# Will this change to a Trainium2 kernel pass its check?

The kernel runs 4 model parts in a row (deberta, fastc, griffin, zamba) on the 8 cores of one Trainium2 chip. It is written with Tile and Bass and kept as a source tree under src/, which a build step joins into one file. The check builds it, runs it in the instruction-level simulator with the race detector on, and compares the outputs with a reference. The source before the change passes.

## The change

~~~diff
--- a/src/common/norms.py
+++ b/src/common/norms.py
@@ -1,6 +1,8 @@
+from src.common import warm
 from src.common.arena import Span
 from src.common.kit import ALU, F32
 CHUNK = 512
+WARM_BANK, WARM = 3, 7
 def spans(first, last):
     return [Span("ln_stats", 48, first, last, copies=2), Span("ln_mv", 8, first, last, copies=2), Span("ln_rstd", 4, first, last, copies=2)]
 def rstd_of(k, var, n, eps, scale=1.0):
@@ -9,6 +11,7 @@
     nc.gpsimd.tensor_tensor(out=r[:n], in0=r[:n], in1=k["neghalf"][:n], op=ALU.pow)
     return r[:n]
 def layer_stats(k, x, eps):
+    warm.keep(k, WARM_BANK, WARM)
     n, width = x.shape
     pieces = -(-width // CHUNK)
     step = width // pieces
--- a/src/deberta/attention.py
+++ b/src/deberta/attention.py
@@ -1,4 +1,4 @@
-from src.common import softmax
+from src.common import softmax, warm
 from src.common.arena import Banks
 from src.common.kit import ALU, BF, F32
 from src.deberta import qkv
@@ -28,4 +28,6 @@
     units = [unit(h, qt, turned[h % 2]) for h in range(HPC) for qt in range(PER_HEAD)]
     softmax.run(k, units, Banks(k, [0, 2], 2), Banks(k, [4, 5]), jobs, 2)
     k.window.post(0, out[:].rearrange("p h u q -> p h (u q)"), rearrange="R p h (S t) -> S p h R t")
+    k.stream.after("d_mix", k["d_mixr"][0:1, 0, 0, 0:16])
+    warm.keep(k, 3, 10)
 
--- a/src/deberta/plan.py
+++ b/src/deberta/plan.py
@@ -1,7 +1,7 @@
 from src.common import norms, softmax, vectors
 from src.common.arena import Span
 from src.common.columns import Columns, row, rows_of
-from src.common.stream import Load
+from src.common.stream import Gate, Load
 from src.deberta.config import D, FF, HPC, KD, KF, OWN, Q, TOKENS, WID
 GAINS = {"ga": "g_a", "gm": "g_m", "bm": "b_m"}
 ROWS = {"bo": "b_o", "ba": "b_a", "bdown": "b_down"}
@@ -36,5 +36,5 @@
         Load("d_wo", [128, 8, D], [((every, slice(0, 4)), wo[0:128]), ((slice(0, 64), slice(4, 8)), wo[128:192])]),
     ]
     out += [Load(f"d_up{i}", [128, KD, 1024], [((every, every, every), up[:, :, i * 1024 : (i + 1) * 1024])]) for i in range(FF // 1024)]
-    return out + [Load(f"d_down{i}", [128, 8, D], [((every, every, every), down[:, i * 8 : (i + 1) * 8, :])]) for i in range(KF // 8)]
+    return out + [Gate("d_mix")] + [Load(f"d_down{i}", [128, 8, D], [((every, every, every), down[:, i * 8 : (i + 1) * 8, :])]) for i in range(KF // 8)]
 
--- a/src/fastc/attention.py
+++ b/src/fastc/attention.py
@@ -1,4 +1,4 @@
-from src.common import softmax
+from src.common import softmax, warm
 from src.common.arena import Banks
 from src.common.kit import ALU, BF, F32
 from src.fastc.config import EDGE, OWN, WIN
@@ -24,4 +24,6 @@
                      ((slice(0, 7), right), (slice(1, 8), slice(0, EDGE))), ((7, right), (0, slice(0, EDGE)))):
         nc.gpsimd.tensor_copy(out=out[(slice(None), *dst)], in_=out[(slice(None), *src)])
     k.window.post(0, out[:].rearrange("p s t -> p (s t)"), rearrange="R p (S t) -> S p R t")
+    k.stream.after("f_mix", k["f_mixr"][0:1, 0, 0:16])
+    warm.keep(k, 3, 8)
 
--- a/src/fastc/plan.py
+++ b/src/fastc/plan.py
@@ -1,7 +1,7 @@
 from src.common import norms, softmax, vectors
 from src.common.arena import Span
 from src.common.columns import Columns, row, rows_of
-from src.common.stream import Load
+from src.common.stream import Gate, Load
 from src.fastc.config import D, FF, HD, KD, KF, OWN, TAPS, TOKENS, WIN
 GAINS = {"gout": "g_out", "bout": "b_out"}
 ROWS = {"bf1": "b_f1down", "bo": "b_o", "bpw2": "b_pw2", "bf2": "b_f2down"}
@@ -51,5 +51,5 @@
         c += ap.shape[2]
     wo = ins["fastc_w_o"].rearrange("(h e) n -> e h n", e=HD)
     mid = [Load("f_qkv", [128, KD, c], pieces), whole("f_wo", [64, 8, D], wo), whole("f_pw1", [128, KD, 1024], tiles("w_pw1")), whole("f_pw2", [128, KD, D], tiles("w_pw2"))]
-    return ffn(1) + mid + ffn(2)
+    return ffn(1) + mid + [Gate("f_hall")] + ffn(2) + [Gate("f_mix")]
 
--- a/src/fastc/qkv.py
+++ b/src/fastc/qkv.py
@@ -1,4 +1,4 @@
-from src.common import norms
+from src.common import norms, warm
 from src.common.arena import Banks
 from src.common.kit import ALU, F32, ds
 from src.common.matmul import accumulate
@@ -46,6 +46,8 @@
     k.stream.release("f_qkv")
 def run(k):
     gather(k)
+    k.stream.after("f_hall", k["f_hall"][0:1, 0, 0:16])
+    warm.keep(k, 3, 18)
     edges(k)
     project(k)
 
--- a/src/griffin/inproj.py
+++ b/src/griffin/inproj.py
@@ -1,4 +1,4 @@
-from src.common import norms
+from src.common import norms, warm
 from src.common.arena import Banks
 from src.common.kit import AF, ALU, F32
 from src.common.matmul import accumulate
@@ -18,10 +18,12 @@
     banks = Banks(k, [4, 5])
     norms.turn(k, banks, yn[:], KB, lambda f, ps: nc.vector.tensor_copy(out=ynT[:, f, :], in_=ps))
     k.window.post(0, ynT[:], repeat="R p k t -> S p k (R t)")
+    k.stream.after("g_h", k["g_h"][0:1, 0, 0:16])
     norms.turn(k, banks, y1[:], KB, lambda f, ps: nc.vector.tensor_copy(out=y1T[:, 0, f, :], in_=ps))
     nc.vector.tensor_copy(out=y1T[:, 1], in_=y1T[:, 0])
     k.window.post(1, y1T[:].rearrange("p c f t -> p (c f) t"), rearrange="R p S t -> S p (R t)")
     k.window.deliver(y1[:])
+    warm.keep(k, 3, 16)
 def prepare(k):
     k.t["g_us"] = [k.sb("g_u", [128, TOKENS + PAD]) for _ in range(2)]
     for t in k["g_us"]:
--- a/src/zamba/plan.py
+++ b/src/zamba/plan.py
@@ -2,7 +2,7 @@
 from src.common.arena import Span
 from src.common.columns import Columns, row, rows_of
 from src.common.kit import ds
-from src.common.stream import Load
+from src.common.stream import Gate, Load
 from src.zamba.config import CH, COLS, FT, HEADS, INNER, KB, PAD, STATE, TAPS, TILES, TOKENS
 ROW = TOKENS * 2
 CHUNK = 256
@@ -36,6 +36,7 @@
     z, u, wo, group = tiles("w_z"), tiles("w_u"), tiles("w_o"), (k.rank("sync") // 4) * STATE
     out = [chunk(f"z_z{i}", [((every,) * 3, z[:, :, i * CHUNK : (i + 1) * CHUNK])]) for i in range(2)]
     out += [chunk(f"z_v{i}", [((every,) * 3, u[:, :, ds(k.rank("sync") * CH + i * CHUNK, CHUNK)])]) for i in range(2)]
+    out.append(Gate("g_h"))
     out.append(chunk("z_pg", [((every, every, slice(i * STATE, (i + 1) * STATE)), u[:, :, ds(group + INNER + 2 * i * STATE, STATE)]) for i in range(2)]))
     out.append(Load("z_dtw", [128, 2 * KB, HEADS], [((every,) * 3, tiles("w_dt"))]))
     return out + [Load(f"z_wo{i}", [128, HEADS, 1024], [((every,) * 3, wo[:, :, i * 1024 : (i + 1) * 1024])]) for i in range(2)]
~~~

## Review

The diff adds Gate entries to three load plans, stream.after calls in four places and warm.keep calls in norms.py and elsewhere. This look starts from those names in the diff: where are Gate, stream.after and warm.keep defined and which places in src/ already use them?

~~~text
$ grep -rnE 'Gate|stream\.after|warm|def after' src
src/schedule.py:2:from src.common import consts, export, mlp, warm
src/schedule.py:122:        spans = consts.spans(STAGES[0], STAGES[-1]) + warm.spans(STAGES[0], STAGES[-1]) + mlp.spans("d.mlp", "f.ffn2") + d_plan.spans() + f_plan.spans() + g_plan.spans() + z_plan.spans()
src/schedule.py:127:        warm.build(k)
src/common/stream.py:6:class Gate:
src/common/stream.py:34:            if isinstance(load, Gate):
src/common/stream.py:49:    def after(self, name, arrived):
src/common/stream.py:50:        if isinstance(self.loads[self.begun], Gate) and self.loads[self.begun].name == name:
src/common/stream.py:56:            self.loads = [x for x in self.loads if not (isinstance(x, Gate) and x.name == name)]
~~~

The grep placed Gate at src/common/stream.py line 6, its handling at line 34 and after at lines 49 to 56; no existing line constructs a Gate or calls after. Read from that result: how does a Gate hold back loads, and what does after do when the Gate is not yet, or already, reached?

~~~text
$ cat -n src/common/stream.py | sed -n '1,80p'
1	from src.common.kit import BF
2	RING_BYTES = 96 * 1024
3	SEMAPHORES = 14
4	PIECE_BYTES = 2048
5	DMA_DONE = 16
6	class Gate:
7	    def __init__(self, name):
8	        self.name = name
9	class Load:
10	    def __init__(self, name, shape, pieces):
11	        self.name, self.shape, self.nbytes = name, shape, 2
12	        for d in shape[1:]:
13	            self.nbytes *= d
14	        self.pieces = [p for piece in pieces for p in split(*piece)]
15	def split(where, src):
16	    tiles = src.shape[1]
17	    step = max(1, PIECE_BYTES // (2 * src.shape[2]))
18	    first = where[1].start or 0
19	    for lo in range(0, tiles, step):
20	        hi = min(tiles, lo + step)
21	        yield (where[0], slice(first + lo, first + hi), *where[2:]), src[:, lo:hi, :]
22	class Stream:
23	    def __init__(self, kit, loads, base=0):
24	        self.kit, self.base, self.loads, self.tiles = kit, base, loads, {}
25	        self.sems = [kit.tc.alloc_semaphore(f"ring{i}") for i in range(SEMAPHORES)]
26	        self.held, self.head, self.begun, self.turn = [], 0, 0, 0
27	    def room(self, nbytes):
28	        off = self.head if self.head + nbytes <= RING_BYTES else 0
29	        clear = all(off + nbytes <= o or o + n <= off for _, o, n in self.held)
30	        return off if clear and len(self.held) < SEMAPHORES else None
31	    def issue(self, count=1):
32	        k = self.kit
33	        for load in self.loads[self.begun : self.begun + count]:
34	            if isinstance(load, Gate):
35	                return
36	            off = self.room(load.nbytes)
37	            if off is None:
38	                return
39	            sem = self.sems[self.turn % SEMAPHORES]
40	            self.turn += 1
41	            tile = k.arena.at("w_" + load.name, self.base + off, load.shape, BF)
42	            with k.tc.tile_critical(name="load_" + load.name, done={(sem, DMA_DONE * len(load.pieces)): [tile]}):
43	                for where, src in load.pieces:
44	                    k.nc.sync.dma_start(out=tile[where], in_=src).then_inc(sem, DMA_DONE)
45	            self.tiles[load.name] = tile
46	            self.held.append((load.name, off, load.nbytes))
47	            self.head = off + -(-load.nbytes // 32) * 32
48	            self.begun += 1
49	    def after(self, name, arrived):
50	        if isinstance(self.loads[self.begun], Gate) and self.loads[self.begun].name == name:
51	            tick = self.kit.sb("tick", [1, 16], arrived.dtype)
52	            self.kit.nc.sync.dma_start(out=tick[:, : arrived.shape[-1]], in_=arrived)
53	            self.begun += 1
54	            self.issue(len(self.loads))
55	        else:
56	            self.loads = [x for x in self.loads if not (isinstance(x, Gate) and x.name == name)]
57	    def get(self, name):
58	        return self.tiles[name]
59	    def release(self, *names):
60	        for name in names:
61	            assert any(h[0] == name for h in self.held), name
62	            self.held = [h for h in self.held if h[0] != name]
63	        self.issue(len(self.loads))
~~~

Lines 31 to 56 of stream.py showed that issue stops at a Gate, and that after either allocates tick with sb, queues its DMA on nc.sync and issues, or deletes a Gate not reached. From the grep hits at schedule.py lines 122 and 127: in what order do the stages run, and how are spans and the stream set up?

~~~text
$ cat -n src/schedule.py | sed -n '1,80p'
1	from contextlib import ExitStack
2	from src.common import consts, export, mlp, warm
3	from src.common.arena import Arena
4	from src.common.kit import ALU, Kit, ds
5	from src.common.stream import RING_BYTES, Stream
6	from src.deberta import attention as d_attention
7	from src.deberta import inputs as d_inputs
8	from src.deberta import mlp as d_mlp
9	from src.deberta import output as d_output
10	from src.deberta import plan as d_plan
11	from src.deberta import qkv as d_qkv
12	from src.deberta.config import STAGES as D_STAGES
13	from src.fastc import attention as f_attention
14	from src.fastc import conv as f_conv
15	from src.fastc import ffn as f_ffn
16	from src.fastc import inputs as f_inputs
17	from src.fastc import output as f_output
18	from src.fastc import plan as f_plan
19	from src.fastc import qkv as f_qkv
20	from src.fastc import tail as f_tail
21	from src.fastc.config import STAGES as F_STAGES
22	from src.griffin import channels as g_channels
23	from src.griffin import inproj as g_inproj
24	from src.griffin import inputs as g_inputs
25	from src.griffin import mlp as g_mlp
26	from src.griffin import output as g_output
27	from src.griffin import plan as g_plan
28	from src.griffin import recurrent as g_recurrent
29	from src.griffin.config import STAGES as G_STAGES
30	from src.zamba import inproj as z_inproj
31	from src.zamba import inputs as z_inputs
32	from src.zamba import output as z_output
33	from src.zamba import plan as z_plan
34	from src.zamba import ssd as z_ssd
35	from src.zamba.config import STAGES as Z_STAGES
36	STAGES = D_STAGES + F_STAGES + G_STAGES + Z_STAGES
37	def load_inputs(k):
38	    d_inputs.load(k)
39	    f_inputs.load(k)
40	    g_inputs.load(k)
41	    z_inputs.load(k)
42	    z_inputs.patterns(k)
43	def deberta(k):
44	    d_inputs.turn_x(k)
45	    d_qkv.first(k)
46	    d_attention.run(k)
47	    d_output.run(k)
48	    d_mlp.run(k, lambda: f_inputs.build(k))
49	def build_later_layers(k):
50	    g_inputs.build(k)
51	    z_inputs.build(k)
52	def fastc(k):
53	    y0 = export.rows(k, 0, 96, 768)
54	    f_qkv.expect(k, y0)
55	    f_ffn.first(k, lambda: build_later_layers(k))
56	    f_qkv.run(k)
57	    f_attention.run(k)
58	    export.store(k, 0, y0)
59	    f_output.run(k)
60	    f_conv.run(k)
61	    g_inputs.fold_weights(k)
62	    f_ffn.second(k, lambda: k.idle(4))
63	    y1 = export.rows(k, 1, 96, 512)
64	    g_inproj.expect(k, y1)
65	    f_tail.run(k)
66	    return y1
67	def griffin(k, y1):
68	    z_inputs.fold_weights(k)
69	    g_inproj.gather(k)
70	    g_inproj.prepare(k)
71	    k.idle(5)
72	    u, parts = [], []
73	    for half in range(2):
74	        u.append(g_channels.expect(k, "g_uall"))
75	        parts.append(g_inproj.project(k, half))
76	        k.idle(4)
77	    export.store(k, 1, y1)
78	    ts = []
79	    for half in range(2):
80	        ts.append(g_channels.expect(k, "g_tall"))
~~~

The same stream.py lines leave open where tick is placed and whether a span names it. The grep hits at schedule.py lines 122 and 127 point to the build: which spans reach the arena, and when is warm.build called relative to the stream?

~~~text
$ cat -n src/schedule.py | sed -n '81,160p'
81	        g_recurrent.scan(k, half, g_recurrent.gates(k, u[half]), *parts[half])
82	        k.idle(5)
83	    k.stream.release("g_ri")
84	    ahead = []
85	    for half in range(2):
86	        ahead.append(g_output.expect(k))
87	        g_output.project(k, half, ts[half])
88	        k.idle(4)
89	    k.stream.release("g_wo")
90	    got = g_mlp.expect(k)
91	    g_mlp.down(k, g_mlp.hidden(k, *ahead[0]))
92	    return got, ahead[1]
93	def zamba(k, got, ahead):
94	    y2, y3 = export.columns(k, 2, 4, 128), export.columns(k, 3, 2, 256)
95	    z_inproj.expect(k)
96	    hid = g_mlp.hidden(k, *ahead)
97	    k.stream.release("g_gu")
98	    g_mlp.finish(k, 0, got)
99	    z_inproj.gather(k)
100	    got = g_mlp.expect(k)
101	    g_mlp.down(k, hid)
102	    k.stream.release("g_down")
103	    z_inproj.norm_factor(k)
104	    k.idle(99)
105	    z_inproj.project(k)
106	    z_inproj.residual(k)
107	    z_inproj.convolution(k)
108	    z_output.expect(k, y2)
109	    z_ssd.run(k)
110	    z_output.squares(k)
111	    g_mlp.finish(k, 1, got)
112	    z_output.project(k)
113	    k.window.deliver(g_mlp.rows(k)[:])
114	    export.store(k, 2, y2)
115	    k.open(root=y3)
116	    k.window.deliver(z_output.finish(k)[:]).close()
117	    export.store(k, 3, y3)
118	def run(tc, ins, outs):
119	    k = Kit(tc, ins, outs)
120	    k.add, k.ds = ALU.add, ds
121	    with ExitStack() as stack:
122	        spans = consts.spans(STAGES[0], STAGES[-1]) + warm.spans(STAGES[0], STAGES[-1]) + mlp.spans("d.mlp", "f.ffn2") + d_plan.spans() + f_plan.spans() + g_plan.spans() + z_plan.spans()
123	        k.arena = Arena(tc, stack, spans, STAGES, RING_BYTES)
124	        k.stream = Stream(k, d_plan.loads(k.ins) + f_plan.loads(k.ins) + g_plan.loads(k.ins) + z_plan.loads(k))
125	        stack.enter_context(tc.manual_schedule())
126	        consts.build(k)
127	        warm.build(k)
128	        load_inputs(k)
129	        deberta(k)
130	        zamba(k, *griffin(k, fastc(k)))
~~~

schedule.py lines 37 to 130 gave the stage order and one stream over four plans, but no tick span by name. From the diff's arrival tiles and tick: where are d_mixr, f_hall, f_mixr, g_h, window.post and warm's spans defined, and does any span name tick or any further line use nc.sync?

~~~text
$ grep -rnE 'd_mixr|f_hall|f_mixr|"g_h"|tick|nc\.sync|window\.|def (post|keep|deliver|expect|open|sb|at|idle)\b' src
src/griffin/output.py:5:def expect(k):
src/griffin/output.py:17:    k.window.post(0, x1g[:], repeat="R p t -> S p R t")
src/griffin/output.py:18:    k.window.post(1, rms.own_squares(k, "g", 7, [x1[:, here]])[:], repeat="R p t -> S (R p) t")
src/griffin/inproj.py:8:def expect(k, root):
src/griffin/inproj.py:9:    k.open(k.sb("g_h", [128, KB, 768])[:], k.sb("g_x", [128, 768])[:], root=root)
src/griffin/inproj.py:20:    k.window.post(0, ynT[:], repeat="R p k t -> S p k (R t)")
src/griffin/inproj.py:23:    k.window.post(1, y1T[:].rearrange("p c f t -> p (c f) t"), rearrange="R p S t -> S p (R t)")
src/griffin/inproj.py:24:    k.window.deliver(y1[:])
src/griffin/inproj.py:30:    nc, cols, wf, h, u = k.nc, k["g_cols_"], k["g_wf"], k["g_h"], k["g_us"]
src/griffin/mlp.py:7:def expect(k):
src/griffin/mlp.py:39:    k.window.post(0, part[:], rearrange="R p S t -> S p R t")
src/griffin/plan.py:12:        s("g_h", KB * 768 * 2, "f.ffn2", "g.proj"), s("g_x", 768 * 2, "f.ffn2", "g.out"),
src/griffin/channels.py:2:def expect(k, name):
src/griffin/channels.py:7:    k.window.post(0, tile[:], repeat="R p t -> S p R t")
src/griffin/channels.py:9:    k.window.post(1, tile[:EXT], repeat="R (g p) t -> S (R p) g t", sizes={"p": PART})
src/deberta/output.py:12:    halves = k["d_mixr"][:].rearrange("p h (g u) t -> p h g (u t)", u=2)
src/deberta/inputs.py:20:        nc.sync.dma_start(out=xs[:, a : a + 2, :], in_=rows[:, a : a + 2, :])
src/deberta/plan.py:15:        Span("d_mix", 4 * Q * 2, "d.attn", "d.out"), Span("d_mixr", 16 * OWN * 2, "d.attn", "d.out"), Span("d_mixo", 8 * OWN * 2, "d.out", "d.out"),
src/deberta/attention.py:11:    k.open(k.sb("d_mixr", [128, 2, 8, OWN])[:])
src/deberta/attention.py:30:    k.window.post(0, out[:].rearrange("p h u q -> p h (u q)"), rearrange="R p h (S t) -> S p h R t")
src/schedule.py:113:    k.window.deliver(g_mlp.rows(k)[:])
src/schedule.py:116:    k.window.deliver(z_output.finish(k)[:]).close()
src/common/warm.py:8:def keep(k, bank, count):
src/common/kit.py:17:    def sb(self, name, shape, dtype=BF):
src/common/kit.py:25:    def idle(self, count):
src/common/kit.py:28:    def open(self, *dsts, root=None):
src/common/kit.py:30:            self.window.close()
src/common/arena.py:39:    def sb(self, name, shape, dtype):
src/common/arena.py:44:    def at(self, name, off, shape, dtype):
src/common/export.py:11:    k.nc.sync.dma_start(out=k.outs[index][:, :], in_=part.buf, cond=k.rank("sync") < 1)
src/common/stream.py:44:                    k.nc.sync.dma_start(out=tile[where], in_=src).then_inc(sem, DMA_DONE)
src/common/stream.py:51:            tick = self.kit.sb("tick", [1, 16], arrived.dtype)
src/common/stream.py:52:            self.kit.nc.sync.dma_start(out=tick[:, : arrived.shape[-1]], in_=arrived)
src/common/consts.py:5:    return [Span("ident", 256, first, last), Span("ident32", 512, first, last), Span("ones", 256, first, last), Span("neghalf", 4, first, last), Span("ones8", 512, first, last), Span("tick", 64, first, last, copies=2)] + [Span(f"eps{e}", 4, first, last) for e in EPS]
src/common/columns.py:29:    def at(self, key, i=0, part=slice(None)):
src/common/bundle.py:4:        self.kit, self.name, self.queue, self.moves = kit, name, queue or kit.nc.sync, []
src/common/exchange.py:23:    def post(self, i, src, **pattern):
src/common/exchange.py:28:    def deliver(self, src):
src/fastc/output.py:5:    ps, w, got = k.ps(0, [128, D], F32), k.stream.get("f_wo"), k["f_mixr"]
src/fastc/plan.py:14:        s("f_hall", KD * TOKENS * 2, "f.ffn1", "f.qkv"), s("f_edge", D * 4, "f.ffn1", "f.out"),
(54 lines in all)
~~~

The grep showed a tick span of 64 bytes with two copies in consts.py line 5, and gave arena.py line 39 for sb. Following sb from stream.py line 51: how does the arena place a name, rotate copies, and decide which bytes other live tiles, including the ring, may share?

~~~text
$ cat -n src/common/arena.py | sed -n '1,75p'
1	from concourse import bass
2	SBUF_BYTES = 192 * 1024
3	BANK_BYTES = 2048
4	BANKS = 8
5	ALIGN = 32
6	class Span:
7	    def __init__(self, name, nbytes, first, last=None, copies=1):
8	        self.name, self.first, self.last, self.copies = name, first, last or first, copies
9	        self.nbytes = -(-nbytes // ALIGN) * ALIGN
10	def lay_out(spans, stages, base):
11	    at = {s: i for i, s in enumerate(stages)}
12	    named = {}
13	    for s in spans:
14	        one = named.setdefault(s.name, (s.nbytes, s.copies, []))
15	        assert one[:2] == (s.nbytes, s.copies) and at[s.first] <= at[s.last], s.name
16	        one[2].append((at[s.first], at[s.last]))
17	    placed, plan = [], {}
18	    def weight(item):
19	        _, (nbytes, copies, lives) = item
20	        return -sum(b - a for a, b in lives), -nbytes * copies
21	    for name, (nbytes, copies, lives) in sorted(named.items(), key=weight):
22	        size = nbytes * copies
23	        busy = sorted((o, o + n) for o, n, other in placed if any(x <= b and a <= y for a, b in lives for x, y in other))
24	        off = base
25	        for lo, hi in busy:
26	            if off + size <= lo:
27	                break
28	            off = max(off, hi)
29	        assert off + size <= SBUF_BYTES, f"{name}: {off + size} bytes of {SBUF_BYTES}"
30	        placed.append((off, size, lives))
31	        plan[name] = (off, nbytes, copies)
32	    return plan
33	class Arena:
34	    def __init__(self, tc, stack, spans, stages, base):
35	        self.plan = lay_out(spans, stages, base)
36	        self.turn = {}
37	        self.sbuf = stack.enter_context(tc.tile_pool(name="arena", bufs=1))
38	        self.psum = stack.enter_context(tc.tile_pool(name="banks", bufs=1, space=bass.MemoryType.PSUM))
39	    def sb(self, name, shape, dtype):
40	        off, nbytes, copies = self.plan[name]
41	        i = self.turn.get(name, 0)
42	        self.turn[name] = i + 1
43	        return self.sbuf.tile(shape, dtype, name=f"{name}_{i}", tag=f"{name}_{i}", offset=off + nbytes * (i % copies))
44	    def at(self, name, off, shape, dtype):
45	        return self.sbuf.tile(shape, dtype, name=name, tag=name, offset=off)
46	    def ps(self, bank, shape, dtype):
47	        i = self.turn["bank"] = self.turn.get("bank", 0) + 1
48	        return self.psum.tile(shape, dtype, name=f"ps{i}", tag=f"ps{i}", offset=bank * BANK_BYTES)
49	class Banks:
50	    def __init__(self, kit, banks, width=1):
51	        self.kit, self.banks, self.width, self.i = kit, banks, width, 0
52	    def take(self, shape, dtype):
53	        bank = self.banks[self.i % len(self.banks)]
54	        self.i += 1
55	        return self.kit.ps(bank, shape, dtype)
~~~

The same grep gave exchange.py lines 23 and 28 for post and deliver, and kit.py line 28 for open. Following window.post in the diff's hunks: when is the arrival tile written, what increments and waits order it, and what can a read of that tile before the window closes wait on?

~~~text
$ cat -n src/common/exchange.py | sed -n '1,60p'
1	from concourse import mybir
2	from concourse.libnrt import PhysicalAddress, get_dma_mask_from_physical, logical_to_physical_core_id
3	CORES = 8
4	GROUPS = [list(range(CORES))]
5	ROOT_ENGINES = 4
6	def route_to_root(arm):
7	    rank = arm.logical % CORES
8	    root = logical_to_physical_core_id(arm.logical - rank, arm.node_id_4, trn_type="TRN2")
9	    free = get_dma_mask_from_physical(arm.pa.phys, root)
10	    usable = [e for e in range(16) if free >> e & 1]
11	    first = rank * ROOT_ENGINES
12	    mask = sum(1 << usable[(first + i) % len(usable)] for i in range(ROOT_ENGINES))
13	    return rank, PhysicalAddress.from_phys(root), mask
14	class Part:
15	    def __init__(self, buf, place, src=None):
16	        self.buf, self.place, self.src = buf, place, src
17	class Window:
18	    def __init__(self, kit, dsts, root=None):
19	        self.kit, self.dsts, self.root = kit, dsts, root
20	        outs = dsts + ([root.buf] if root else [])
21	        self.block = kit.tc.collective(replica_groups=GROUPS, shared_outs=outs, sems=len(outs))
22	        self.cc = self.block.__enter__()
23	    def post(self, i, src, **pattern):
24	        cc, dst = self.cc, self.dsts[i]
25	        inc = cc.remote_dma_broadcast_einops(dst, src, remote_sem=cc.sems[i], **pattern)
26	        cc.wait_inc(cc.sems[i], inc, acquire=[dst])
27	        return self
28	    def deliver(self, src):
29	        cc, root, sem = self.cc, self.root, self.cc.sems[len(self.dsts)]
30	        for arm in self.kit.tc.SwitchCoreId([mybir.EngineType.Pool]):
31	            rank, pa, mask = route_to_root(arm)
32	            cc.remote_dma(root.place(rank), src, remote_sem=sem, pid=pa.pnc, routing_id=pa.rid, dma_engine_mask=mask)
33	            if rank == 0:
34	                cc.wait_inc(sem, CORES * ROOT_ENGINES, acquire=[root.buf])
35	        return self
36	    def close(self):
37	        self.block.__exit__(None, None, None)
~~~

The same grep gave warm.py line 8 for keep, called in the diff with bank 3 and counts of 7 to 18. What does keep run, on which PSUM tile and operands, and can it collide with a live user of bank 3?

~~~text
$ cat -n src/common/warm.py | sed -n '1,40p'
1	from src.common.arena import Span
2	from src.common.kit import BF, F32
3	N = 512
4	def spans(first, last):
5	    return [Span("zeros", 2 * N, first, last)]
6	def build(k):
7	    k.nc.gpsimd.memset(k.sb("zeros", [128, N], BF)[:], 0.0)
8	def keep(k, bank, count):
9	    ps = k.ps(bank, [128, N], F32)
10	    for _ in range(count):
11	        k.nc.tensor.matmul(ps[:], lhsT=k["ident"][:], rhs=k["zeros"][:], start=True, stop=True)
~~~

exchange.py lines 21 to 37 keep the collective open from Window to close; post calls wait_inc with acquire, and deliver switches on Pool. arena.py line 43 rotates two tick copies; warm.py line 9 takes one whole bank. From exchange.py line 26: where does lib define collective and wait_inc, and when does acquire take effect?

~~~text
$ grep -rnE 'def (collective|wait_inc|remote_dma|remote_dma_broadcast_einops|__exit__|_?acquire\w*)|acquire' lib/concourse
(library or docs, not printed)
~~~

warm.py line 9 showed keep claiming all of bank 3 through arena.ps, and the diff puts it inside layer_stats in norms.py. Which calls in src/ reach layer_stats, and which PSUM takers (ps or Banks with width) can cover bank 3?

~~~text
$ grep -rnE 'layer_stats|layer_norm|k\.ps\(|kit\.ps\(|Banks\(|norms\.(norm|layer|stats|apply|rows)' src
src/griffin/output.py:12:    ps = k.ps(6, [128, HALF], F32)
src/griffin/inproj.py:18:    banks = Banks(k, [4, 5])
src/griffin/inproj.py:31:    banks, first = Banks(k, [0, 1, 2, 3]), half * HALF
src/griffin/inproj.py:43:    conv = Banks(k, [4, 5])
src/griffin/mlp.py:13:    banks = Banks(k, [0, 1, 2, 3])
src/griffin/mlp.py:31:    banks, part = Banks(k, [4, 5, 6, 7]), k.sb("g_part", [128, KD, HALF])
src/griffin/mlp.py:43:    ps = k.ps(3, [128, HALF], F32)
src/griffin/mlp.py:47:    ps, out = k.ps(6, [128, 4, 128], BF), k.sb("g_rows", [128, 4, 128])
src/griffin/recurrent.py:9:    banks = Banks(k, [0, 1, 2])
src/deberta/output.py:15:    ps = k.ps(0, [128, 1024], F32)
src/deberta/output.py:27:    mean, rstd = norms.layer_stats(k, y[:], EPS)
src/deberta/output.py:28:    norms.normalize(k, n[:], y[:], mean, rstd)
src/deberta/output.py:31:    norms.turn(k, Banks(k, [4, 5]), n[:], KD, norms.affine_evac(k, hT, lambda i: cols.at("ga", i), lambda i: cols.at("ba", i)))
src/deberta/inputs.py:38:    banks = Banks(k, [4, 5, 6, 7])
src/deberta/mlp.py:9:    ps = k.ps(0, [128, 1024], F32)
src/deberta/mlp.py:13:    feed_forward(k, block, ps[:OWN], hT, hid, Banks(k, [2, 3, 6]), Banks(k, [4, 5]), between)
src/deberta/mlp.py:17:    mean, rstd = norms.layer_stats(k, y[:], EPS)
src/deberta/mlp.py:19:    norms.normalize(k, n[:], y[:], mean, rstd)
src/deberta/attention.py:8:    mx, out = Banks(k, [7]), k.sb("d_mix", [128, 2, 2, Q])
src/deberta/attention.py:29:    softmax.run(k, units, Banks(k, [0, 2], 2), Banks(k, [4, 5]), jobs, 2)
src/deberta/qkv.py:22:    banks = Banks(k, [4, 5, 6])
src/deberta/qkv.py:29:        return lambda: f(k, *args, k.ps(bank, [128, Q], F32))
src/common/warm.py:9:    ps = k.ps(bank, [128, N], F32)
src/common/arena.py:55:        return self.kit.ps(bank, shape, dtype)
src/common/rms.py:8:    ps = k.ps(bank, [128, n], F32)
src/common/rms.py:18:    ps = k.ps(bank, [128, n], F32)
src/common/vectors.py:8:    ps, tile = k.ps(bank, [128, -(-n // 512) * 512], F32), k.sb(name, [ROWS, n])
src/common/columns.py:25:        turned = k.ps(bank, [128, self.n], BF)
src/common/norms.py:11:def layer_stats(k, x, eps):
src/fastc/output.py:5:    ps, w, got = k.ps(0, [128, D], F32), k.stream.get("f_wo"), k["f_mixr"]
src/fastc/tail.py:6:    mean, rstd = norms.layer_stats(k, x4[:], EPS)
src/fastc/tail.py:8:    norms.normalize(k, n[:], x4[:], mean, rstd)
src/fastc/inputs.py:42:        ps, four = k.ps(2 + i, [128, 768], BF), k.sb("f_cs", [128, 6, 128])
src/fastc/conv.py:9:    mean, rstd = norms.layer_stats(k, k["f_x2"][:], EPS)
src/fastc/conv.py:10:    norms.normalize(k, n[:], k["f_x2"][:], mean, rstd)
src/fastc/conv.py:11:    norms.turn(k, Banks(k, [4, 5]), n[:], KD, norms.affine_evac(k, hT, lambda f: cols.at("g_c", f), lambda f: cols.at("b_c", f)), order=k["f_perm"][:])
src/fastc/conv.py:22:    wide(k, Banks(k, [2, 3, 6, 7]), 2 * KD, WIN, weight, lambda kt: hT[:, kt, :], KD, evac, per=2)
src/fastc/conv.py:30:    ps = k.ps(0, [128, D], F32)
src/fastc/conv.py:34:    mean, rstd = norms.layer_stats(k, ps[:OWN], EPS)
src/fastc/conv.py:35:    norms.normalize(k, n[:], ps[:OWN], mean, rstd)
(64 lines in all)
~~~

The 40 printed lines list layer_stats callers in src/deberta and some in src/fastc, then stop short of src/zamba, so the callers and bank users were not shown in full. From norms.py line 11 and bank 3 in the diff: which remaining calls reach layer_stats, and which literal tiles or Banks lists could hold bank 3 then?

~~~text
$ grep -rnE 'layer_stats|k\.ps\([0-9]|Banks\(k, \[[^]]*[23]|bank=3|, 3, \[128' src
src/griffin/output.py:12:    ps = k.ps(6, [128, HALF], F32)
src/griffin/inproj.py:31:    banks, first = Banks(k, [0, 1, 2, 3]), half * HALF
src/griffin/mlp.py:13:    banks = Banks(k, [0, 1, 2, 3])
src/griffin/mlp.py:43:    ps = k.ps(3, [128, HALF], F32)
src/griffin/mlp.py:47:    ps, out = k.ps(6, [128, 4, 128], BF), k.sb("g_rows", [128, 4, 128])
src/griffin/recurrent.py:9:    banks = Banks(k, [0, 1, 2])
src/deberta/output.py:15:    ps = k.ps(0, [128, 1024], F32)
src/deberta/output.py:27:    mean, rstd = norms.layer_stats(k, y[:], EPS)
src/deberta/mlp.py:9:    ps = k.ps(0, [128, 1024], F32)
src/deberta/mlp.py:13:    feed_forward(k, block, ps[:OWN], hT, hid, Banks(k, [2, 3, 6]), Banks(k, [4, 5]), between)
src/deberta/mlp.py:17:    mean, rstd = norms.layer_stats(k, y[:], EPS)
src/deberta/attention.py:29:    softmax.run(k, units, Banks(k, [0, 2], 2), Banks(k, [4, 5]), jobs, 2)
src/common/norms.py:11:def layer_stats(k, x, eps):
src/fastc/output.py:5:    ps, w, got = k.ps(0, [128, D], F32), k.stream.get("f_wo"), k["f_mixr"]
src/fastc/tail.py:6:    mean, rstd = norms.layer_stats(k, x4[:], EPS)
src/fastc/inputs.py:42:        ps, four = k.ps(2 + i, [128, 768], BF), k.sb("f_cs", [128, 6, 128])
src/fastc/conv.py:9:    mean, rstd = norms.layer_stats(k, k["f_x2"][:], EPS)
src/fastc/conv.py:22:    wide(k, Banks(k, [2, 3, 6, 7]), 2 * KD, WIN, weight, lambda kt: hT[:, kt, :], KD, evac, per=2)
src/fastc/conv.py:30:    ps = k.ps(0, [128, D], F32)
src/fastc/conv.py:34:    mean, rstd = norms.layer_stats(k, ps[:OWN], EPS)
src/fastc/conv.py:40:    ps = k.ps(1, [128, D], F32)
src/fastc/attention.py:21:    softmax.run(k, units, Banks(k, [0, 2], 2), Banks(k, [4, 5]))
src/fastc/ffn.py:9:    mean, rstd = norms.layer_stats(k, x, EPS)
src/fastc/ffn.py:12:    ps = k.ps(0, [128, D], F32)
src/fastc/ffn.py:16:    feed_forward(k, body, ps[:OWN], hT, hid, Banks(k, [1, 2, 3]), Banks(k, [6, 7]), between)
src/fastc/qkv.py:13:    mean, rstd = norms.layer_stats(k, x1[:OWN], EPS)
src/fastc/qkv.py:28:    banks = Banks(k, [0, 1, 2, 3])
src/zamba/output.py:11:    banks, part = Banks(k, [0, 1, 2, 3]), k.sb("z_part", [128, FT, TOKENS])
src/zamba/output.py:23:    red = k.ps(0, [128, 2 * TOKENS], F32)
src/zamba/output.py:29:    ps, out = k.ps(4, [128, 2, 256], BF), k.sb("z_rows", [128, 2, 256])
src/zamba/inproj.py:19:    banks = Banks(k, [0, 1, 2, 3])
src/zamba/ssd.py:7:    ps, cols = k.ps(6, [128, 2, 2 * HEADS], F32), k.sb("z_run", [128, 2, 2 * HEADS], F32)
src/zamba/ssd.py:39:    ps, G = k.ps(7, [128, 384], F32), k.sb("z_G", [128, 384])
src/zamba/ssd.py:45:    mixes = Banks(k, [2, 3])
~~~

The printed list shows layer_stats callers in src/deberta and src/fastc and no printed caller in src/griffin or src/zamba; bank 3 lists there stand beside them. The lib grep pointed to quad_alltoall.py lines 747 to 757 for wait_inc. Since stream.py line 52 reads while the collective is open: who performs that wait, and how are readers ordered behind it?

~~~text
$ cat -n lib/concourse/kernels/custom_comms/quad_alltoall.py | sed -n '715,790p'
(library or docs, not printed)
~~~

The lines gave the Pool queue for the square stream's wait and said of tile_quad_alltoall, which marks what it receives as writing out_ap, that users of out_ap wait for peers' writes whatever their engine; the wait_inc of the plain collective was not shown. Worked through: gate order, tick copies, ring offsets and bank 3; entry and exit of the collective stay open. What does the check return for the changed kernel?

## Verdict

1. The change adds four Gates, a tick DMA on nc.sync after arrivals, and idle matmuls into bank 3.
2. Gates: stream.py 33-35 stops at a Gate; lines 50-56 pass it or delete it when it is still ahead. The gated loads follow in plan order, and schedule.py 43-69 calls each arrival's stage before the stages that likely need them. Missing tile: likely closed.
3. Ring: line 28 takes offsets from head and line 39 takes semaphores from turn, so a delay changes neither sequence; room still checks held. Closed for offsets.
4. tick: consts.py 5 reserves 64 bytes, two copies, first to last stage; the tile is at most 32 bytes if the arrivals are BF. Reuse of a copy by the third tick is likely ordered by Tile.
5. Arrival read: exchange.py 26 declares dst acquired, and the lib page read says, of the out_ap of tile_quad_alltoall, that its consumers wait whatever their engine; that this holds here too is likely. The sync queue blocks until peers post; what those posts need likely stands earlier in program order. This risk weighs most: g_h is read between post 0 and post 1 in an open collective, whose entry and exit were not read. Weighed as open, likely harmless.
6. Bank 3: warm.py 9-11 takes a fresh tile. The printed layer_stats callers lie in deberta and fastc, some beside bank 0 and 1 accumulators; the bank 3 pools there look finished or not yet begun. Likely no live tile is overwritten.
7. Outcome: passes.

Forecast: passes.

## The check

~~~text
tile_stack_deberta_fastc_griffin_zamba.py: 50 modules, 1718 lines
Relative error of output 0 in the simulator: 3.490e-03
Relative error of output 1 in the simulator: 4.743e-03
Relative error of output 2 in the simulator: 7.249e-03
Relative error of output 3 in the simulator: 8.370e-03
1 passed
~~~

## What the pass rests on

The check passed, so no order left open in the trace fired in this run. The norms.py hunk claims a bank inside layer_stats, and the grep showed conv.py line 34 handing that function ps[:OWN] from bank 0 of line 30. Is that accumulator still read after layer_stats begins, so that the choice of bank guards it?

~~~text
$ cat -n src/fastc/conv.py | sed -n '26,48p'
26	    return uT
27	def run(k):
28	    nc, cols = k.nc, k["f_cols_"]
29	    uT = gated(k)
30	    ps = k.ps(0, [128, D], F32)
31	    for f in range(KD):
32	        accumulate(nc, ps[:OWN, f * 128 : (f + 1) * 128], [(uT[:, f, j : j + OWN], k["f_diag"][:, j, f, :]) for j in range(TAPS)])
33	    n, sT = k.sb("f_n", [OWN, D]), k.sb("f_sT", [128, KD, OWN])
34	    mean, rstd = norms.layer_stats(k, ps[:OWN], EPS)
35	    norms.normalize(k, n[:], ps[:OWN], mean, rstd)
36	    def silu(f, turned):
37	        nc.scalar.activation(out=sT[:, f, :], in_=turned, func=AF.Silu, bias=cols.at("b_dw", f), scale=cols.at("g_dw", f))
38	    norms.turn(k, Banks(k, [4, 5]), n[:], KD, silu)
39	    w = k.stream.get("f_pw2")
40	    ps = k.ps(1, [128, D], F32)
41	    narrow(k, ps[:OWN], D, lambda f: sT[:, f, :], lambda f: w[:, f, :], KD, (k["f_bpw2"],))
42	    k.stream.release("f_pw2")
43	    nc.vector.tensor_tensor(out=k.sb("f_x3", [OWN, D], F32)[:], in0=ps[:OWN], in1=k["f_x2"][:OWN], op=ALU.add)
~~~

The same question has a second side in norms.py, whose line 11 in the earlier grep starts layer_stats. In what order do the warm.keep claim and the reads of x stand there in the changed kernel, and which engines read x?

~~~text
$ cat -n src/common/norms.py | sed -n '1,45p'
1	from src.common import warm
2	from src.common.arena import Span
3	from src.common.kit import ALU, F32
4	CHUNK = 512
5	WARM_BANK, WARM = 3, 7
6	def spans(first, last):
7	    return [Span("ln_stats", 48, first, last, copies=2), Span("ln_mv", 8, first, last, copies=2), Span("ln_rstd", 4, first, last, copies=2)]
8	def rstd_of(k, var, n, eps, scale=1.0):
9	    nc, r = k.nc, k.sb("ln_rstd", [128, 1], F32)
10	    nc.vector.tensor_scalar(out=r[:n], in0=var, scalar1=scale, scalar2=eps, op0=ALU.mult, op1=ALU.add)
11	    nc.gpsimd.tensor_tensor(out=r[:n], in0=r[:n], in1=k["neghalf"][:n], op=ALU.pow)
12	    return r[:n]
13	def layer_stats(k, x, eps):
14	    warm.keep(k, WARM_BANK, WARM)
15	    n, width = x.shape
16	    pieces = -(-width // CHUNK)
17	    step = width // pieces
18	    st, mv = k.sb("ln_stats", [128, pieces, 6], F32), k.sb("ln_mv", [128, 2], F32)
19	    for i in range(pieces):
20	        k.nc.vector.bn_stats(out=st[:n, i, :], in_=x[:, i * step : (i + 1) * step])
21	    k.nc.vector.bn_aggr(out=mv[:n], in_=st[:n].rearrange("p a b -> p (a b)"))
22	    return mv[:n, 0:1], rstd_of(k, mv[:n, 1:2], n, eps)
23	def normalize(k, out, x, mean, rstd):
24	    k.nc.vector.tensor_scalar(out=out, in0=x, scalar1=mean, scalar2=rstd, op0=ALU.subtract, op1=ALU.mult)
25	def turn(k, banks, src, tiles, evac, order=None):
26	    n = src.shape[0]
27	    perm = k["ident"][:n, :n] if order is None else order
28	    per = 1024 // n if n <= 128 else 1
29	    for lo in range(0, tiles, per):
30	        hi = min(tiles, lo + per)
31	        ps = banks.take([128, hi - lo, n], src.dtype)
32	        for i in range(lo, hi):
33	            k.nc.tensor.transpose(ps[:, i - lo, :], src[:, i * 128 : (i + 1) * 128], perm)
34	        for i in range(lo, hi):
35	            evac(i, ps[:, i - lo, :])
36	def affine_evac(k, out, gain, bias):
37	    def evac(i, ps):
38	        k.nc.vector.tensor_scalar(out=out[:, i, :], in0=ps, scalar1=gain(i), scalar2=bias(i), op0=ALU.mult, op1=ALU.add)
39	    return evac
~~~

arena.py line 48 places a PSUM tile by offset with a fresh tag, in a pool under the manual_schedule of schedule.py line 125. What do the library's lines say of a new tile at an offset that an earlier tile, still to be read, holds: a wait for its release, or a plain overwrite?

~~~text
$ grep -rnE 'manual_schedule|waiting for tile slot|overlap.*(tile|offset)|offset=.*releas|releas.*(overlap|offset)' lib/concourse/tile_rust.pyi
(library or docs, not printed)
~~~

conv.py lines 34 and 35 read ps[:OWN] after norms.py line 14 has claimed its bank, and that bank is 3, not theirs; whether the choice guards those reads is not shown. The stub's one hit, tile_rust.pyi line 667, did not show what an overlapping tile does. What do the pages in docs/ say happens to an earlier tile when its slot is taken again?

~~~text
$ grep -rnE 'manual_schedule|tile slot|overlapp|later (access|read|use) (of|to) (the|an) (old|earlier)|released (before|after|when)|program order' docs
(library or docs, not printed)
~~~

The grep pointed to docs/trainium-docs/programming-models/02-tile.md line 184, which says each listed engine, or every engine if none is listed, keeps written order in a manual region while Tile still allocates tiles and adds the waits that the data needs; it did not show what a second claim of a live slot does. Do the following lines say how an offset tile waits for the earlier one?

~~~text
$ cat -n docs/trainium-docs/programming-models/02-tile.md | sed -n '182,240p'
(library or docs, not printed)
~~~

The page's line 206 says the compile stops with a deadlock when the pool slot that an instruction needs can be freed solely by one written behind it on its own engine; conv.py's last printed reads of bank 0 are on vector, so a bank swap might merely wait. The order of post before the tick read in deberta/attention.py is taken instead. Does the kernel still pass with those two lines swapped?

The order that guards the tick DMA is window.post before stream.after. post names d_mixr in acquire, so a later read of d_mixr waits for the peers' writes. With stream.after written first, the sync DMA of stream.py line 52 reads d_mixr before its post has named that tile in acquire, so it has no announced arrival to wait for. If the stream stands at the Gate there, it should copy bytes that no writer has put into d_mixr, a bad read, or it should race with the peers' writes.

~~~diff
--- a/src/deberta/attention.py
+++ b/src/deberta/attention.py
@@ -27,7 +27,7 @@
     turned = [k.sb("sm_pT", [128, softmax.KT, Q], BF) for _ in range(2)]
     units = [unit(h, qt, turned[h % 2]) for h in range(HPC) for qt in range(PER_HEAD)]
     softmax.run(k, units, Banks(k, [0, 2], 2), Banks(k, [4, 5]), jobs, 2)
+    k.stream.after("d_mix", k["d_mixr"][0:1, 0, 0, 0:16])
     k.window.post(0, out[:].rearrange("p h u q -> p h (u q)"), rearrange="R p h (S t) -> S p h R t")
-    k.stream.after("d_mix", k["d_mixr"][0:1, 0, 0, 0:16])
     warm.keep(k, 3, 10)
 
~~~

The check fails with a bad read: the tick DMA on the sync queue reads d_mixr uninitialized or potentially conflicting, before any arrival; a race report against the peers' writes is the less likely form.

~~~text
tile_stack_deberta_fastc_griffin_zamba.py: 50 modules, 1718 lines
E   concourse.bass_interp.WorkerFailure: Worker process crashed during simulation: 1 (exit code 1), 2 (exit code 1), 3 (exit code 1), 4 (exit code 1), 5 (exit code 1), 6 (exit code 1), 7 (exit code 1), 8 (exit code 1)
E   Worker 1 raised RuntimeError: Attempt to read data for sbuf tensor d_mixr_0_432 (id: 48) accessed memory that's potentially conflicting with
E     - d_x_0_122 (debug: Some(OpDebugInfo(OpDebugInfoData { op_name: None, tensorizer_id: None, filename: Some("tile_stack_deberta_fastc_griffin_zamba.py"), lineno: Some(98), bass_funcname: Some("common_arena__Arena.sb"), kernel_name: Some("test_tile_stack_deberta_fastc_griffin_zamba:timed_kernel"), 
E    [len(self.mem_ids) = 435]
E   caused by RuntimeError: in instruction I-708: OpDebugInfo(OpDebugInfoData { op_name: None, tensorizer_id: None, filename: Some("tile_stack_deberta_fastc_griffin_zamba.py"), lineno: Some(235), bass_funcname: Some("common_stream__Stream.after"), kernel_name: Some("test_tile_stack_deberta_fastc_griffin_zamba:timed_kernel"), 
E   (The other workers' errors are in this exception's `raised`, and on stderr.)
1 failed
~~~

## Why

In src/deberta/attention.py of the changed kernel, window.post stands before stream.after. Line 26 of src/common/exchange.py names the destination, here d_mixr, in acquire; at the Gate, line 52 of src/common/stream.py then queues the tick DMA on nc.sync, which reads d_mixr. The kernel passed with that order. With the two lines swapped, worker 1 failed in Stream.after: the read of d_mixr_0_432 met bytes that potentially conflicted with d_x_0_122, so they were not last written through d_mixr. That run bears out the order for d_mixr; the runs do not isolate the orders at f_hall, f_mixr and g_h, the Gate positions, the ring, or the choice of bank 3. In these runs, the kernel held where reads of d_mixr were written after its post, and failed where the tick read was written before it.

Read before the verdict: src/common/stream.py:1-80, src/schedule.py:1-80, src/schedule.py:81-160, src/common/arena.py:1-75, src/common/exchange.py:1-60, src/common/warm.py:1-40, lib/concourse/kernels/custom_comms/quad_alltoall.py:715-790.
